# Will this change to a Trainium2 kernel pass its check?

The kernel runs 3 model parts in a row (tinystar, lstm, stablelm) on the 8 cores of one Trainium2 chip. It is written with Tile and Bass and kept as a source tree under src/, which a build step joins into one file. The check builds it, runs it in the instruction-level simulator with the race detector on, and compares the outputs with a reference. The source before the change passes.

## The change

~~~diff
--- a/src/tinystar/load.py
+++ b/src/tinystar/load.py
@@ -27,18 +27,16 @@
     for h, name in enumerate(("b_o", "b_down")):
         load(p.rows[l][0:1, h * D:(h + 1) * D], ins["tinystar_" + name][l:l + 1, :])
     s.done(lane, p.rows[l], p.other16[l])
-def first_columns(s, arena, c, p, l, bank, lane):
+def first_columns(s, arena, c, p, l, bank):
     nc = s.lanes.nc
     n = HEADS + 1
     ps = arena.bank16(bank)[:, 0:n]
-    s.pe.wait(lane, lane.n)
     k = s.pe.mark(nc.tensor.transpose(ps, p.vrows[l][:], c.ident[0:n, 0:n]))
     s.done(s.pe, p.vrows[l])
-    s.dve.wait(lane, lane.n)
     s.dve.mark(nc.vector.tensor_copy(p.vec[l][:, 0:G_M], p.vec16[l][:]))
     s.dve.wait(s.pe, k)
     s.dve.mark(nc.vector.tensor_scalar(p.vec[l][:, B_Q:B_KV], ps[:, 0:HEADS], SCALE, None, Alu.mult))
-    s.dve.mark(nc.vector.tensor_copy(p.vec[l][:, B_KV:B_KV + 1], ps[:, HEADS:n]))
+    s.give(bank, s.dve, s.dve.mark(nc.vector.tensor_copy(p.vec[l][:, B_KV:B_KV + 1], ps[:, HEADS:n])))
     s.done(s.dve, p.vec[l], p.vec16[l])
 def other_columns(s, p, l):
     s.dve.mark(s.lanes.nc.vector.tensor_copy(p.vec[l][:, G_M:B_Q], p.other16[l][:]))
@@ -49,7 +47,7 @@
     down = ins["tinystar_w_down"][l, :, :].rearrange("(b p k) n -> b p k n", p=P, k=KT)
     w_o = ins["tinystar_w_o"][l, :, :].rearrange("(u k e) n -> u e k n", u=2, e=E)
     run = RUN if l else LONG
-    loads = [p.slots.load(view("tinystar_w_q"), run), p.slots.halves(w_o[0], w_o[1], run)]
+    loads = [p.slots.load(view("tinystar_w_q")), p.slots.halves(w_o[0], w_o[1], run)]
     return loads + [p.slots.load(up[:, :, b * D:(b + 1) * D], run) for b in range(BLOCKS)] + [p.slots.load(down[b], run) for b in range(BLOCKS)]
 def loads(ins, p, l):
     return [key_value_weights(ins, p, l), *blocks(ins, p, l)]
--- a/src/tinystar/project.py
+++ b/src/tinystar/project.py
@@ -2,6 +2,7 @@
 from src.common.order import Section
 from src.common.types import P, Act, Alu
 from src.common.warm import warm
+from src.tinystar import load
 from src.tinystar.config import B_A, B_KV, B_Q, E, G_A, KT, PARTS, PER, ROWS, SCALE
 Q_BANKS = (4, 5, 1, 2, 3, 6)
 def round_off(s, p):
@@ -10,14 +11,17 @@
     s.dve.mark(s.lanes.nc.vector.tensor_tensor(low[:], p.x32[:], high[:], Alu.subtract))
     s.done(s.act, high, p.x32)
     s.done(s.dve, *p.x, p.x32)
-def normed(s, arena, c, p, l, gain, bias, x):
+def normed(s, arena, c, p, l, gain, bias, x, columns=None):
     vec = p.vec[l]
     ready = max(norm.centre(s, p.xn[:, part], x[:, part], p) for part in PARTS)
-    tiles = []
-    for h, (lane, ks) in enumerate(((s.dve, range(4)), (s.act, range(4, KT)))):
+    tiles, halves = [], ((s.dve, range(4)), (s.act, range(4, KT)))
+    ends = [norm.turn(s, c, 6 + h, arena.bank16(6 + h), [p.xn[:, k::KT] for k in ks], ready) for h, (_, ks) in enumerate(halves)]
+    if columns:
+        columns()
+        s.act.wait(s.dve, s.dve.n)
+    for h, (lane, ks) in enumerate(halves):
         ps = arena.bank16(6 + h)
-        n = norm.turn(s, c, 6 + h, ps, [p.xn[:, k::KT] for k in ks], ready)
-        lane.wait(s.pe, n)
+        lane.wait(s.pe, ends[h])
         for i, k in enumerate(ks):
             out = norm.scale(s, lane, p.ht[:, k, :], ps[:, i * P:(i + 1) * P], vec[:, gain + k:gain + k + 1], vec[:, bias + k:bias + k + 1])
             tiles.append((lane, out))
@@ -59,7 +63,8 @@
     norm.power(lanes, c, p)
     with Section(lanes, f"project{l}") as s:
         x = p.x32 if l else p.tokens
-        tiles = normed(s, arena, c, p, l, G_A, B_A, x)
+        columns = None if l else lambda: load.first_columns(s, arena, c, p, 0, 4)
+        tiles = normed(s, arena, c, p, l, G_A, B_A, x, columns)
         s.done(s.dve, p.mv, p.xn, x)
         keys_values(s, arena, p, l, tiles)
         s.done(s.pe, p.xn, c.ident)
--- a/src/tinystar/start.py
+++ b/src/tinystar/start.py
@@ -40,9 +40,7 @@
         s.done(s.pe, p.qt)
         norm.stats(s, [p.tokens[:, part] for part in PARTS], p, EPS)
         s.done(s.dve, p.tokens)
-        load.first_columns(s, arena, c, p, 0, 4, vectors)
-        s.done(s.pe, arena.pairs[2], c.ident)
-        s.done(s.dve, arena.pairs[2])
+        s.done(s.pe, c.ident)
         load.other_vectors(s, ins, p, 0, others)
         load.first_vectors(s, ins, p, 1, others)
         load.other_vectors(s, ins, p, 1, others)
@@ -55,9 +53,7 @@
     with Section(lanes, "vectors") as s:
         load.other_columns(s, p, 0)
         load.other_columns(s, p, 1)
-        load.first_columns(s, arena, c, p, 1, 5, Arrived())
+        load.first_columns(s, arena, c, p, 1, 5)
         s.done(s.pe, arena.pairs[2], c.ident)
         s.done(s.dve, arena.pairs[2])
-class Arrived:
-    n = 0
 
~~~

## Review

The diff moves first_columns for layer 0 from the start section into the project section, drops its two lane waits, and adds s.give on the bank. This look reads src/tinystar/start.py, whose hunks drop the vectors argument: what ordered the vector loads before the transpose, and which section held them?

~~~text
$ cat -n src/tinystar/start.py | sed -n '1,65p'
1	from src.common import moves, norm
2	from src.common.order import Section
3	from src.common.types import F32, P, Alu
4	from src.common.warm import warm
5	from src.tinystar import load
6	from src.tinystar.config import E, EPS, NEG, PARTS, ROWS
7	def gaps(nc, gap):
8	    for g in range(P // ROWS):
9	        nc.gpsimd.iota(gap[ROWS * g:ROWS * (g + 1), :], [[-128, 2], [-1, 8], [-8, 16]], base=0, channel_multiplier=8,
10	                       allow_small_or_imprecise_dtypes=True)
11	def rows_beyond(s, p):
12	    nc = s.lanes.nc
13	    s.dve.mark(nc.vector.memset(p.qt[E:P, :, :], 0.0))
14	    s.dve.mark(nc.vector.memset(p.kt[E:P, :, :], 1.0))
15	    s.dve.mark(nc.vector.memset(p.vt[:, :, E:], 1.0))
16	    s.done(s.dve, p.qt, p.kt, p.vt)
17	def masks(s, arena, c, p, gap):
18	    nc = s.lanes.nc
19	    s.dve.mark(nc.vector.tensor_scalar(gap[:], gap[:], c.core[:, 0:1], 0.0, Alu.add, Alu.is_ge))
20	    s.dve.wait_self()
21	    n = s.dve.mark(nc.vector.tensor_scalar(p.mask[:], gap[:], 1.0, -NEG, Alu.subtract, Alu.mult))
22	    s.pe.wait(s.dve, n)
23	    ps = arena.bank16(6)[:, 0:2 * P]
24	    n = moves.turn(s, c, ps, [p.mask[:, j * P:(j + 1) * P] for j in range(2)])
25	    moves.copy_after(s, s.act, p.maskt[:].rearrange("p j n -> p (j n)"), ps, (s.pe, n))
26	    s.done(s.dve, gap, p.mask, c.core)
27	    s.done(s.act, p.maskt, arena.pairs[3])
28	    s.done(s.pe, arena.pairs[3])
29	def run(lanes, arena, c, p, stream, ins, vectors, others):
30	    nc = lanes.nc
31	    gap = arena.region("act", skip=36 * 1024).take("gap", [P, 2 * P], F32)
32	    gaps(nc, gap)
33	    with Section(lanes, "start") as s:
34	        load.first_vectors(s, ins, p, 0, vectors, nc.scalar)
35	        stream.pump(s, 2)
36	        c.load_core(s)
37	        rows_beyond(s, p)
38	        s.pe.wait(s.dve, s.dve.n - 2)
39	        warm(s, arena, 0, c.ident[E:P, :], p.qt[E:P, 0, :], 8)
40	        s.done(s.pe, p.qt)
41	        norm.stats(s, [p.tokens[:, part] for part in PARTS], p, EPS)
42	        s.done(s.dve, p.tokens)
43	        load.first_columns(s, arena, c, p, 0, 4, vectors)
44	        s.done(s.pe, arena.pairs[2], c.ident)
45	        s.done(s.dve, arena.pairs[2])
46	        load.other_vectors(s, ins, p, 0, others)
47	        load.first_vectors(s, ins, p, 1, others)
48	        load.other_vectors(s, ins, p, 1, others)
49	    return gap
50	def later(lanes, arena, c, p, gap):
51	    with Section(lanes, "masks") as s:
52	        masks(s, arena, c, p, gap)
53	        s.done(s.pe, p.mask, c.ident)
54	def second_vectors(lanes, arena, c, p):
55	    with Section(lanes, "vectors") as s:
56	        load.other_columns(s, p, 0)
57	        load.other_columns(s, p, 1)
58	        load.first_columns(s, arena, c, p, 1, 5, Arrived())
59	        s.done(s.pe, arena.pairs[2], c.ident)
60	        s.done(s.dve, arena.pairs[2])
61	class Arrived:
62	    n = 0
~~~

In start.py line 34 loads the layer 0 vectors on a lane named vectors with nc.scalar, and line 43 waited on that lane through first_columns; Section start held both. This look reads src/common/order.py, imported at line 2 of start.py: what do Section, done, give, wait and mark do on entry and exit, and does anything there order a later section behind the vectors DMA?

~~~text
$ cat -n src/common/order.py | sed -n '1,80p'
1	class Lane:
2	    def __init__(self, engine, sem):
3	        self.engine, self.sem, self.n, self.seen = engine, sem, 0, {}
4	    def mark(self, inst, by=1):
5	        inst.then_inc(self.sem, by)
6	        self.n += by
7	        return self.n
8	    def wait(self, other, n):
9	        if n > self.seen.get(other, 0):
10	            self.engine.wait_ge(other.sem, n)
11	            self.seen[other] = n
12	    def wait_self(self):
13	        self.wait(self, self.n)
14	class Lanes:
15	    def __init__(self, tc, dmas):
16	        nc = tc.nc
17	        self.tc, self.nc = tc, nc
18	        self.spare = [tc.alloc_semaphore(f"dma{i}") for i in range(dmas)]
19	        self.pe = Lane(nc.tensor, tc.alloc_semaphore("lane_pe"))
20	        self.act = Lane(nc.scalar, tc.alloc_semaphore("lane_act"))
21	        self.dve = Lane(nc.vector, tc.alloc_semaphore("lane_dve"))
22	        self.pool = Lane(nc.gpsimd, tc.alloc_semaphore("lane_pool"))
23	        self.sp = Lane(nc.sync, None)
24	        self.dmas = []
25	    def dma(self):
26	        lane = Lane(None, self.spare.pop(0))
27	        self.dmas.append(lane)
28	        return lane
29	class Section:
30	    def __init__(self, lanes, name):
31	        self.lanes, self.name, self.keys, self.credits, self.arrivals = lanes, name, {}, {}, {}
32	        self.ends, self.hands, self.banks = {}, [], {}
33	        self.pe, self.act, self.dve, self.pool, self.sp = lanes.pe, lanes.act, lanes.dve, lanes.pool, lanes.sp
34	    def _all(self):
35	        return [self.pe, self.act, self.dve, self.pool, self.sp, *self.lanes.dmas]
36	    def __enter__(self):
37	        for lane in self._all():
38	            lane.n, lane.seen = 0, {}
39	        self.guard = self.lanes.tc.tile_critical(name=self.name, done=self.keys)
40	        self.guard.__enter__()
41	        return self
42	    def done(self, lane, *tensors):
43	        self.banks.update({(lane, t.name): (lane.n, t) for t in tensors if t.name.startswith("banks")})
44	        self.ends.setdefault(lane, {}).update((t.name, t) for t in tensors if not t.name.startswith("banks"))
45	    def hand(self, lane, *tensors, skip=0):
46	        self.hands.append((lane, lane.n + skip, tensors))
47	    def alone(self, c, lane, *tensors):
48	        self.hand(lane, *tensors)
49	        lane.mark(lane.engine.copy(c.spark[:], c.minus_half[:]) if lane is self.act else lane.engine.engine_nop())
50	    def early(self, lane, *tensors):
51	        lane.engine.clobber_nop([lane.engine.lower_ap(t[:]) for t in tensors])
52	    def give(self, what, lane, n=None):
53	        self.credits.setdefault(what, []).append((lane, lane.n if n is None else n))
54	    def claim(self, lane, *what):
55	        for one in what:
56	            for other, n in self.credits.pop(one, ()):
57	                lane.wait(other, n)
58	    def arrived(self, lane, tensor):
59	        for dma, n in self.arrivals.get(tensor.name, ()):
60	            lane.wait(dma, n)
61	    def load(self, lane, out, in_, *tensors, engine=None, run=None):
62	        cap = {"max_dma_last_dim": run} if run else {}
63	        n = lane.mark((engine or self.lanes.nc.sync).dma_start(out=out, in_=in_, **cap), 16)
64	        if tensors:
65	            self.done(lane, *tensors)
66	        return n
67	    def __exit__(self, *args):
68	        if args[0] is None:
69	            for (lane, _), (n, bank) in self.banks.items():
70	                self.keys.setdefault((lane.sem, n), []).append(bank[:])
71	            for lane, n, tensors in self.hands:
72	                self.keys.setdefault((lane.sem, min(n, lane.n)), []).extend(t[:] for t in tensors)
73	            for lane in self._all():
74	                if lane.n:
75	                    self.keys.setdefault((lane.sem, lane.n), []).extend(t[:] for t in self.ends.get(lane, {}).values())
76	        return self.guard.__exit__(*args)
~~~

order.py lines 36-41 and 67-76 show counts reset on entry and tensors released through keys of tile_critical; credits bind only where claim runs (lines 54-57). How Tile orders sections is not shown there. This look reads src/tinystar/project.py, which now runs first_columns: who uses and claims banks 4, 6 and 7, who reads vec, and which done calls cover the bank?

~~~text
$ cat -n src/tinystar/project.py | sed -n '1,80p'
1	from src.common import moves, norm
2	from src.common.order import Section
3	from src.common.types import P, Act, Alu
4	from src.common.warm import warm
5	from src.tinystar.config import B_A, B_KV, B_Q, E, G_A, KT, PARTS, PER, ROWS, SCALE
6	Q_BANKS = (4, 5, 1, 2, 3, 6)
7	def round_off(s, p):
8	    high, low = p.x
9	    s.dve.wait(s.act, moves.copy(s, s.act, high[:], p.x32[:]))
10	    s.dve.mark(s.lanes.nc.vector.tensor_tensor(low[:], p.x32[:], high[:], Alu.subtract))
11	    s.done(s.act, high, p.x32)
12	    s.done(s.dve, *p.x, p.x32)
13	def normed(s, arena, c, p, l, gain, bias, x):
14	    vec = p.vec[l]
15	    ready = max(norm.centre(s, p.xn[:, part], x[:, part], p) for part in PARTS)
16	    tiles = []
17	    for h, (lane, ks) in enumerate(((s.dve, range(4)), (s.act, range(4, KT)))):
18	        ps = arena.bank16(6 + h)
19	        n = norm.turn(s, c, 6 + h, ps, [p.xn[:, k::KT] for k in ks], ready)
20	        lane.wait(s.pe, n)
21	        for i, k in enumerate(ks):
22	            out = norm.scale(s, lane, p.ht[:, k, :], ps[:, i * P:(i + 1) * P], vec[:, gain + k:gain + k + 1], vec[:, bias + k:bias + k + 1])
23	            tiles.append((lane, out))
24	    return tiles
25	def chain(s, out, weights, p, tiles):
26	    for k in range(KT):
27	        s.pe.wait(*tiles[k])
28	        last = s.lanes.nc.tensor.matmul(out, lhsT=weights(k), rhs=p.ht[:, k, :], start=k == 0, stop=k == KT - 1)
29	    return s.pe.mark(last)
30	def keys_values(s, arena, p, l, tiles):
31	    out = arena.bank(0)[:, 0:P]
32	    n = chain(s, out, lambda k: p.wkv[l][:, k, :], p, tiles)
33	    s.dve.wait(s.pe, n)
34	    s.dve.mark(s.lanes.nc.vector.tensor_scalar(p.kv[:], out, p.vec[l][:, B_KV:B_KV + 1], None, Alu.add))
35	    s.hand(s.dve, p.kv)
36	    s.done(s.dve, arena.pairs[0])
37	    s.done(s.pe, p.wkv[l], arena.pairs[0])
38	def queries(s, arena, p, l, w, tiles):
39	    nc = s.lanes.nc
40	    for n, bank in enumerate(Q_BANKS):
41	        out = arena.bank(bank)[:, 0:P]
42	        s.claim(s.pe, bank)
43	        ready = chain(s, out, lambda k: w[:, k, n * P:(n + 1) * P], p, tiles)
44	        for half, lane in enumerate((s.act, s.dve)):
45	            h, rows = 2 * n + half, slice(half * E, (half + 1) * E)
46	            dst = p.qt[0:E, h // PER, :].rearrange("p (m h i) -> p m h i", h=PER, i=ROWS)[:, :, h % PER, :]
47	            src, bias = out[rows].rearrange("p (m i) -> p m i", i=ROWS), p.vec[l][rows, B_Q + h:B_Q + h + 1]
48	            lane.wait(s.pe, ready)
49	            if half:
50	                lane.mark(nc.vector.tensor_scalar(dst, src, SCALE, bias, Alu.mult, Alu.add))
51	            else:
52	                lane.mark(nc.scalar.activation(dst, src, Act.Identity, bias=bias, scale=SCALE))
53	            s.give(bank, lane)
54	            s.done(lane, arena.pairs[bank // 2])
55	    s.done(s.pe, p.ht, *arena.pairs)
56	    s.done(s.dve, p.qt, p.vec[l])
57	    s.done(s.act, p.qt, p.vec[l])
58	def run(lanes, arena, c, p, l):
59	    norm.power(lanes, c, p)
60	    with Section(lanes, f"project{l}") as s:
61	        x = p.x32 if l else p.tokens
62	        tiles = normed(s, arena, c, p, l, G_A, B_A, x)
63	        s.done(s.dve, p.mv, p.xn, x)
64	        keys_values(s, arena, p, l, tiles)
65	        s.done(s.pe, p.xn, c.ident)
66	        w = p.slots.take()
67	        queries(s, arena, p, l, w, tiles)
68	        if l:
69	            round_off(s, p)
70	        s.claim(s.pe, 5)
71	        warm(s, arena, 5, c.ident[:], w[:, 0, 0:512], 10)
72	        p.slots.free(s, w)
73	        c.table(s, Act.Exp)
74	        s.done(s.dve, p.ht, p.rstd)
75	        s.done(s.act, p.ht)
~~~

The earlier looks left open how norm.turn, norm.scale and norm.centre wait and mark. This look reads src/common/norm.py, called by normed in the diff: which bank claims does turn make, and would the wait of the act lane on the dve lane added in normed be met by marks ahead of it?

~~~text
$ cat -n src/common/norm.py | sed -n '1,70p'
1	from contextlib import nullcontext
2	from src.common import moves
3	from src.common.types import Act, Alu
4	def stats(s, chunks, p, eps):
5	    for i, x in enumerate(chunks):
6	        s.dve.mark(s.lanes.nc.vector.bn_stats(p.st[:, i, :], x))
7	    finish_stats(s, p, eps)
8	def finish_stats(s, p, eps):
9	    nc = s.lanes.nc
10	    s.dve.wait_self()
11	    s.dve.mark(nc.vector.bn_aggr(p.mv[:], p.st[:]))
12	    s.dve.wait_self()
13	    s.dve.mark(nc.vector.tensor_scalar(p.rstd[:], p.mv[:, 1:2], eps, None, Alu.add))
14	    s.hand(s.dve, p.rstd, p.st, p.mv)
15	def power(lanes, c, p, send=None):
16	    with lanes.tc.issue_after(send.ins) if send is not None else nullcontext():
17	        lanes.nc.gpsimd.tensor_tensor(p.rstd[:], p.rstd[:], c.minus_half[:], Alu.pow)
18	def centre(s, out, x, p):
19	    return s.dve.mark(s.lanes.nc.vector.tensor_scalar(out, x, p.mv[:, 0:1], p.rstd[:, 0:1], Alu.subtract, Alu.mult))
20	def turn(s, c, bank, ps, tiles, ready):
21	    s.claim(s.pe, bank)
22	    s.pe.wait(s.dve, ready)
23	    return moves.turn(s, c, ps, tiles)
24	def scale(s, lane, out, ps, gain, bias):
25	    nc = s.lanes.nc
26	    if lane is s.dve:
27	        return lane.mark(nc.vector.tensor_scalar(out, ps, gain, bias, Alu.mult, Alu.add))
28	    return lane.mark(nc.scalar.activation(out, ps, Act.Identity, bias=bias, scale=gain))
~~~

norm.py lines 18-23 have centre and turn: the act wait is on dve marks already issued, so no cycle shows there; scale at lines 24-28 reads gain and bias on dve without a self wait, while finish_stats lines 10-13 uses wait_self. This look reads load.py: which lanes load vrows and vec16, with which done, and how are the slots loads issued?

~~~text
$ cat -n src/tinystar/load.py | sed -n '1,60p'
1	import concourse.bass as bass
2	from src.common.stream import LONG, RUN, Load
3	from src.common.types import P, Alu
4	from src.tinystar.config import B_A, B_KV, B_M, B_Q, B_UP, BLOCKS, D, E, G_A, G_M, HEADS, KT, SCALE
5	def first(s, ins, c, p, lane):
6	    view = ins["tinystar_x"].rearrange("(i c) d -> i c d", c=8)[:, bass.ds(c.pid, 1), :]
7	    return s.load(lane, p.tokens[:], view.rearrange("i c d -> i (c d)"), p.tokens)
8	def key_value_weights(ins, p, l):
9	    view = lambda name: ins[name][l, :, :].rearrange("(p k) n -> p k n", k=KT)
10	    return Load(p.wkv[l], (p.wkv[l][:, :, 0:E], view("tinystar_w_k")), (p.wkv[l][:, :, E:P], view("tinystar_w_v")))
11	def first_vectors(s, ins, p, l, lane, engine=None):
12	    load = lambda out, in_: s.load(lane, out, in_, engine=engine)
13	    for at, name in ((G_A, "g_a"), (B_A, "b_a")):
14	        load(p.vec16[l][:, at:at + KT], ins["tinystar_" + name][l, :].rearrange("(p k) -> p k", k=KT))
15	    heads = ins["tinystar_b_q"][l, :].rearrange("(h e) -> h e", e=E)
16	    for h, name in enumerate(("b_k", "b_v")):
17	        cols = slice(h * E, (h + 1) * E)
18	        load(p.vrows[l][0:HEADS, cols], heads)
19	        load(p.vrows[l][HEADS:HEADS + 1, cols], ins["tinystar_" + name][l:l + 1, :])
20	    s.done(lane, p.vrows[l], p.vec16[l])
21	def other_vectors(s, ins, p, l, lane):
22	    load = lambda out, in_: s.load(lane, out, in_)
23	    for at, name in ((G_M, "g_m"), (B_M, "b_m")):
24	        load(p.other16[l][:, at - G_M:at - G_M + KT], ins["tinystar_" + name][l, :].rearrange("(p k) -> p k", k=KT))
25	    up = ins["tinystar_b_up"][l, :].rearrange("(b p k) -> p b k", p=P, k=KT)
26	    load(p.other16[l][:, B_UP - G_M:].rearrange("p (b k) -> p b k", k=KT), up)
27	    for h, name in enumerate(("b_o", "b_down")):
28	        load(p.rows[l][0:1, h * D:(h + 1) * D], ins["tinystar_" + name][l:l + 1, :])
29	    s.done(lane, p.rows[l], p.other16[l])
30	def first_columns(s, arena, c, p, l, bank, lane):
31	    nc = s.lanes.nc
32	    n = HEADS + 1
33	    ps = arena.bank16(bank)[:, 0:n]
34	    s.pe.wait(lane, lane.n)
35	    k = s.pe.mark(nc.tensor.transpose(ps, p.vrows[l][:], c.ident[0:n, 0:n]))
36	    s.done(s.pe, p.vrows[l])
37	    s.dve.wait(lane, lane.n)
38	    s.dve.mark(nc.vector.tensor_copy(p.vec[l][:, 0:G_M], p.vec16[l][:]))
39	    s.dve.wait(s.pe, k)
40	    s.dve.mark(nc.vector.tensor_scalar(p.vec[l][:, B_Q:B_KV], ps[:, 0:HEADS], SCALE, None, Alu.mult))
41	    s.dve.mark(nc.vector.tensor_copy(p.vec[l][:, B_KV:B_KV + 1], ps[:, HEADS:n]))
42	    s.done(s.dve, p.vec[l], p.vec16[l])
43	def other_columns(s, p, l):
44	    s.dve.mark(s.lanes.nc.vector.tensor_copy(p.vec[l][:, G_M:B_Q], p.other16[l][:]))
45	    s.done(s.dve, p.vec[l], p.other16[l])
46	def blocks(ins, p, l):
47	    view = lambda name: ins[name][l, :, :].rearrange("(p k) n -> p k n", k=KT)
48	    up = view("tinystar_w_up")
49	    down = ins["tinystar_w_down"][l, :, :].rearrange("(b p k) n -> b p k n", p=P, k=KT)
50	    w_o = ins["tinystar_w_o"][l, :, :].rearrange("(u k e) n -> u e k n", u=2, e=E)
51	    run = RUN if l else LONG
52	    loads = [p.slots.load(view("tinystar_w_q"), run), p.slots.halves(w_o[0], w_o[1], run)]
53	    return loads + [p.slots.load(up[:, :, b * D:(b + 1) * D], run) for b in range(BLOCKS)] + [p.slots.load(down[b], run) for b in range(BLOCKS)]
54	def loads(ins, p, l):
55	    return [key_value_weights(ins, p, l), *blocks(ins, p, l)]
~~~

project.py showed queries claiming banks at line 42 and every pair released by pe at line 55. The columns in load.py are indexed by names from config. This grep asks for the values of G_A, B_A, G_M, B_Q, B_KV, LONG and RUN, and where the slots load and halves functions take a run argument: is the default uncapped?

~~~text
$ grep -rnE 'G_M\b|B_KV\b|\bLONG\b|\bRUN\b|def load\b|def load\(|def halves|vec16|vrows|second_vectors|start\.run|start\.later' src
src/tinystar/layers.py:4:    gap = start.run(lanes, arena, c, p, stream, ins, *vectors)
src/tinystar/layers.py:9:            start.later(lanes, arena, c, p, gap)
src/tinystar/layers.py:12:            start.second_vectors(lanes, arena, c, p)
src/tinystar/config.py:13:G_A, B_A, G_M, B_M, B_UP, B_Q, B_KV = 0, 6, 12, 18, 24, 36, 48
src/tinystar/start.py:54:def second_vectors(lanes, arena, c, p):
src/tinystar/project.py:5:from src.tinystar.config import B_A, B_KV, B_Q, E, G_A, KT, PARTS, PER, ROWS, SCALE
src/tinystar/project.py:34:    s.dve.mark(s.lanes.nc.vector.tensor_scalar(p.kv[:], out, p.vec[l][:, B_KV:B_KV + 1], None, Alu.add))
src/tinystar/plan.py:3:from src.tinystar.config import B_Q, D, E, G_M, GROUPS, JT, KT, LAYERS, UT, VECTORS
src/tinystar/plan.py:42:        self.vrows = [const.take(f"ts_vrows{l}", [VECTORS - B_Q, P], BF16) for l in range(LAYERS)]
src/tinystar/plan.py:43:        self.vec16 = [const.take(f"ts_vec16{l}", [P, G_M], BF16) for l in range(LAYERS)]
src/tinystar/plan.py:44:        self.other16 = [const.take(f"ts_other16{l}", [P, B_Q - G_M], BF16) for l in range(LAYERS)]
src/tinystar/ffn.py:5:from src.tinystar.config import B_M, B_UP, BLOCKS, D, EPS, G_M, KT, PARTS, UT
src/tinystar/ffn.py:86:        normed(s, arena, c, p, l, G_M, B_M, p.x32)
src/tinystar/load.py:2:from src.common.stream import LONG, RUN, Load
src/tinystar/load.py:4:from src.tinystar.config import B_A, B_KV, B_M, B_Q, B_UP, BLOCKS, D, E, G_A, G_M, HEADS, KT, SCALE
src/tinystar/load.py:14:        load(p.vec16[l][:, at:at + KT], ins["tinystar_" + name][l, :].rearrange("(p k) -> p k", k=KT))
src/tinystar/load.py:18:        load(p.vrows[l][0:HEADS, cols], heads)
src/tinystar/load.py:19:        load(p.vrows[l][HEADS:HEADS + 1, cols], ins["tinystar_" + name][l:l + 1, :])
src/tinystar/load.py:20:    s.done(lane, p.vrows[l], p.vec16[l])
src/tinystar/load.py:23:    for at, name in ((G_M, "g_m"), (B_M, "b_m")):
src/tinystar/load.py:24:        load(p.other16[l][:, at - G_M:at - G_M + KT], ins["tinystar_" + name][l, :].rearrange("(p k) -> p k", k=KT))
src/tinystar/load.py:26:    load(p.other16[l][:, B_UP - G_M:].rearrange("p (b k) -> p b k", k=KT), up)
src/tinystar/load.py:35:    k = s.pe.mark(nc.tensor.transpose(ps, p.vrows[l][:], c.ident[0:n, 0:n]))
src/tinystar/load.py:36:    s.done(s.pe, p.vrows[l])
src/tinystar/load.py:38:    s.dve.mark(nc.vector.tensor_copy(p.vec[l][:, 0:G_M], p.vec16[l][:]))
src/tinystar/load.py:40:    s.dve.mark(nc.vector.tensor_scalar(p.vec[l][:, B_Q:B_KV], ps[:, 0:HEADS], SCALE, None, Alu.mult))
src/tinystar/load.py:41:    s.dve.mark(nc.vector.tensor_copy(p.vec[l][:, B_KV:B_KV + 1], ps[:, HEADS:n]))
src/tinystar/load.py:42:    s.done(s.dve, p.vec[l], p.vec16[l])
src/tinystar/load.py:44:    s.dve.mark(s.lanes.nc.vector.tensor_copy(p.vec[l][:, G_M:B_Q], p.other16[l][:]))
src/tinystar/load.py:51:    run = RUN if l else LONG
src/common/stream.py:2:RUN, LONG = 512, 1536
src/common/stream.py:18:    def load(self, view, run=RUN):
src/common/stream.py:21:        return Load(t, *split(t[:], view, 1 if run == RUN else 2), run=run)
src/common/stream.py:22:    def halves(self, low, high, run=RUN):
src/common/stream.py:23:        load, n = self.load(low), 1 if run == RUN else 2
src/common/order.py:61:    def load(self, lane, out, in_, *tensors, engine=None, run=None):
src/build.py:158:def load(name):
src/stablelm/config.py:5:RUN = 4 * E
src/stablelm/plan.py:2:from src.stablelm.config import BATCH, CHUNK, GROUPS, HALF, HEADS, KT, OWN, PER, ROT, RUN
src/stablelm/plan.py:21:        self.raw = [keys.take(f"sl_raw{i}", [P, CHUNK, RUN], BF16) for i in range(BATCH // CHUNK)]
(42 lines in all)
~~~

norm.py lines 10-13 wait on the dve lane's own count between dependent dve instructions, and the change puts dve writes of vec directly ahead of dve reads in scale. This grep in docs asks whether two instructions of one engine are ordered by program order alone for the race detector, or need a semaphore wait.

~~~text
$ grep -rnE '(same engine|same-engine|program order|in.order|pipelin|race detector|wait_self)' docs
(library or docs, not printed)
~~~

The grep pointed to docs/trainium-docs/engines/02-vector-engine.md lines 313-354, which bear on two dve instructions in a row. config.py line 13 puts G_A and B_A within vec columns 0 to G_M, the first copy of first_columns. This look reads what makes a dve instruction held.

~~~text
$ cat -n docs/trainium-docs/engines/02-vector-engine.md | sed -n '311,360p'
(library or docs, not printed)
~~~

The detector's own rule for such a pair is open. This grep in lib asks where it decides same-engine pairs and whether an intervening instruction counts.

~~~text
$ grep -rnE '(same.engine|RaceDetect|race_detect|in.order engine|intervening|held\(|implicit.*order|program order)' lib/concourse
(library or docs, not printed)
~~~

The previous grep named race_detector.pyi, class RaceDetector at line 112, without giving the rule for pairs on one engine. This grep in docs asks for text on what the detector reports for one engine's read after write.

~~~text
$ grep -rnE '([Rr]ace detector.*(engine|wait|semaphore)|(engine|wait|semaphore).*[Rr]ace detector|[Rr]ead-after-write|\bRAW\b|unwaited)' docs
(library or docs, not printed)
~~~

load.py line 20 releases vrows and vec16 on the DMA lane at the end of section start. layers.py, named by the grep, holds the order of start, project, later and second_vectors. In which order do the vectors section and the project sections stand there?

~~~text
$ cat -n src/tinystar/layers.py | sed -n '1,40p'
1	from src.tinystar import attend, ffn, project, start
2	from src.tinystar.config import LAYERS
3	def run(lanes, arena, c, p, stream, exchange, ins, vectors, y, tail, keys):
4	    gap = start.run(lanes, arena, c, p, stream, ins, *vectors)
5	    for l in range(LAYERS):
6	        project.run(lanes, arena, c, p, l)
7	        exchange.gather(p.kvall[l][:], p.kv[:])
8	        if l == 0:
9	            start.later(lanes, arena, c, p, gap)
10	        attend.run(lanes, arena, c, p, l, stream, (14, 16)[l])
11	        if l == 0:
12	            start.second_vectors(lanes, arena, c, p)
13	        beside = (lambda s: attend.clear(s, p)) if l == 0 else lambda s: keys.turn(s, 14)
14	        if l == 0:
15	            ffn.run(lanes, arena, c, p, l, stream, exchange, (1, 1, 0), beside)
16	        else:
17	            ffn.run(lanes, arena, c, p, l, stream, exchange, (2, 3, 0), beside, y, tail)
~~~

order.py line 39 passes keys to tile_critical as done, and how a later section is made to wait for those keys is still open: does Tile, at the entry of a critical section, wait for the DMA lane semaphore on tiles the section reads, such as vrows and vec16? This grep asks for the text of tile_critical in docs.

~~~text
$ grep -rnE tile_critical docs
(library or docs, not printed)
~~~

The last lines showed that project for layer 0 runs before the vectors section (layers.py lines 5-12), and that Tile leaves the order among the instructions of one section's body to the kernel, also on one engine (docs/trainium-docs/programming-models/02-tile.md). The detector's own rule for one engine stayed unread. Does the unwaited dve read of vec[0] fire?

## Verdict

1. The change moves layer 0's first_columns from section start into project0, after both turns, drops its DMA waits, and loads w_q with the default run.
2. Before, the dve lane wrote vec[0] in start and released it at that section's end (order.py 73-75); project0 read it in a later section.
3. Vector loads: load.py 20 releases vrows and vec16 on the DMA lane, through the done keys of section start; that Tile makes the reads in project0 wait for them is a guess. Likely closed.
4. Bank 4: give now records the last dve read; project.py 42 claims bank 4 before the query matmul, and line 55 releases the pairs for pe. Closed.
5. Deadlock: act waits on dve marks already issued, dve waits on transpose k, and before that the section's own lines make pe wait only on ready. No cycle in these lines.
6. w_q: the default is RUN (stream.py 18), which alters the split; the pump's counting was not read, so this stays open but weighs little.
7. Weightiest: the dve copy writes vec[0] columns 0 to 11; scale on dve (norm.py 27) then reads gain G_A = 0 and bias B_A = 6. Behind columns(), normed makes act wait for dve, but not dve for itself; the dve wait on ends[0] is skipped because k is later, and k covers only centre. Tile adds no waits here, and norm.py 10-13 uses wait_self for such pairs. Two dve instructions intervene, but the detector likely still reports the unordered pair.

Forecast: data race.

## The check

~~~text
tile_stack_tinystar_lstm_stablelm.py: 35 modules, 1711 lines
E   concourse.bass_interp.WorkerRaceCondition: Worker process crashed during simulation: 1 (exit code 1), 2 (exit code 1), 3 (exit code 1), 4 (exit code 1), 5 (exit code 1), 6 (exit code 1), 7 (exit code 1), 8 (exit code 1)
E   Worker 1 raised bass_rust.RaceCondition: Single-core race (core 0)
E   READ(timed_kernel/ts_vec0_135) without proper synchronization with prior op WRITE(timed_kernel/ts_vec0_135) which is DVE instruction #17, but this READ is only synchronized with DVE instructions through #16.
E   Prior Instruction I-382 : DVE TensorCopy wait:S[dma12]>=96 out=[dt.float32@timed_kernel/ts_vec0_135_set:[[49, 128], [1, 12]]] in=[dt.bfloat16@timed_kernel/ts_vec160_131_set:[[12, 128], [1, 12]]]  update:S[lane_dve]++1 layer=timed_kernel
E   Current Instruction I-387 : DVE TensorScalarPtr out=[dt.bfloat16@timed_kernel/ts_ht_101_set:[[768, 128], [1, 128]]] in=[dt.bfloat16@banks67_set:[[2048, 128], [1, 128]], dt.float32@timed_kernel/ts_vec0_135_set:[[49, 128], [1, 1]], dt.float32@timed_kernel/ts_vec0_135_set+6:[[49, 128], [1, 1]]] op0=AluOpType.mult reverse0=False op1=AluOpType.add reverse1=False apply_transpose=False is_tensor_scalar_addr=False is_scalar_tensor_tensor=False is_tensor_tensor_scan=False negate_second_output=False  update:S[lane_dve]++1 layer=timed_kernel
E   Prior WRITE AP: PhysicalAccessPattern(ap=[[49, 128], [1, 12]], offset=0, dtype=dt.float32, dynamic_ap_info=None, memref='timed_kernel/ts_vec0_135', memsetref='timed_kernel/ts_vec0_135_set', shape_register=None, bass_ap=None)
E   Current READ AP: PhysicalAccessPattern(ap=[[49, 128], [1, 1]], offset=0, dtype=dt.float32, dynamic_ap_info=None, memref='timed_kernel/ts_vec0_135', memsetref='timed_kernel/ts_vec0_135_set', shape_register=None, bass_ap=None)
E   Shadow view of prior WRITE:63
E   Shadow view of current READ:87
E   Prior Instruction Traceback:
E     File "test_sim_stack_tinystar_lstm_stablelm.py", line 1161, in test_tile_stack_tinystar_lstm_stablelm
E       _rtest()
E     File "test_sim_stack_tinystar_lstm_stablelm.py", line 867, in test_tile_stack_tinystar_lstm_stablelm
E       _ret = tile_stack_tinystar_lstm_stablelm_kernel(tc, ins, outs)
E     File "src/main.py:10, in tile_stack_tinystar_lstm_stablelm_kernel
E       schedule__run(tc, ins, outs)
E     File "src/schedule.py:51, in schedule__run
E       tinystar_layers__run(lanes, arena, c, ts, stream, exchange, ins, vectors, ls.y0, hand_over, keys)
E     File "src/tinystar/layers.py:6, in tinystar_layers__run
E       tinystar_project__run(lanes, arena, c, p, l)
E     File "src/tinystar/project.py:67, in tinystar_project__run
E       tiles = tinystar_project__normed(s, arena, c, p, l, tinystar_config__G_A, tinystar_config__B_A, x, columns)
E     File "src/tinystar/project.py:20, in tinystar_project__normed
E       columns()
E     File "src/tinystar/project.py:66, in <lambda>
E       columns = None if l else lambda: tinystar_load__first_columns(s, arena, c, p, 0, 4)
E     File "src/tinystar/load.py:36, in tinystar_load__first_columns
E       s.dve.mark(nc.vector.tensor_copy(p.vec[l][:, 0:tinystar_config__G_M], p.vec16[l][:]))
E   Current Instruction Traceback:
E     File "test_sim_stack_tinystar_lstm_stablelm.py", line 1161, in test_tile_stack_tinystar_lstm_stablelm
E       _rtest()
E     File "test_sim_stack_tinystar_lstm_stablelm.py", line 867, in test_tile_stack_tinystar_lstm_stablelm
E       _ret = tile_stack_tinystar_lstm_stablelm_kernel(tc, ins, outs)
E     File "src/main.py:10, in tile_stack_tinystar_lstm_stablelm_kernel
E       schedule__run(tc, ins, outs)
E     File "src/schedule.py:51, in schedule__run
E       tinystar_layers__run(lanes, arena, c, ts, stream, exchange, ins, vectors, ls.y0, hand_over, keys)
E     File "src/tinystar/layers.py:6, in tinystar_layers__run
E       tinystar_project__run(lanes, arena, c, p, l)
E     File "src/tinystar/project.py:67, in tinystar_project__run
...
E     File "src/common/norm.py:27, in common_norm__scale
E       return lane.mark(nc.vector.tensor_scalar(out, ps, gain, bias, common_types__Alu.mult, common_types__Alu.add))
E   caused by RuntimeError: in instruction I-387: OpDebugInfo(OpDebugInfoData { op_name: None, tensorizer_id: None, filename: Some("tile_stack_tinystar_lstm_stablelm.py"), lineno: Some(307), bass_funcname: Some("common_norm__scale"), kernel_name: Some("test_tile_stack_tinystar_lstm_stablelm:timed_kernel"), 
E   (The other workers' errors are in this exception's `raised`, and on stderr.)
1 failed
~~~

## Finding the cause

The check answered yes: the race detector names the unwaited dve read of ts_vec0 in scale, and I-382 waits on dma12 for 96, so the vector loads are ordered ahead of that copy. This patch puts a wait of dve on its own count behind columns() in normed: does the check then pass?

The detector names I-382, the DVE TensorCopy of load.py line 36 that writes ts_vec0 columns 0 to 11, and I-387, the DVE TensorScalarPtr of norm.py line 27 that reads columns 0 and 6 of it. The write is DVE instruction 17, and the read is synchronized only through 16. The change moved first_columns(…, 0, 4) out of section start, whose end released vec[0] to the later section, into columns() at project.py line 20. Right behind it act waits for dve, but dve does not wait for its own count. The wait of dve on ends[0] is skipped by the seen count, since k came later on pe, and k follows only the centre marks, not the copy. Tile leaves the order among the instructions of one section's body to the kernel, so no wait orders the DVE write and the DVE read.

~~~diff
--- a/src/tinystar/project.py
+++ b/src/tinystar/project.py
@@ -19,6 +19,7 @@
     if columns:
         columns()
         s.act.wait(s.dve, s.dve.n)
+        s.dve.wait_self()
     for h, (lane, ks) in enumerate(halves):
         ps = arena.bank16(6 + h)
         lane.wait(s.pe, ends[h])
~~~

The check likely passes. With dve waiting for its own count after columns(), the scale reads of vec[0] follow all three writes of first_columns, as act already does. The wait is on marks already issued ahead on dve, so it cannot block by itself. A second fault hidden behind this one remains possible in the w_q load split.

~~~text
tile_stack_tinystar_lstm_stablelm.py: 35 modules, 1712 lines
Relative error of output 0 in the simulator: 4.566e-03
Relative error of output 1 in the simulator: 4.888e-03
Relative error of output 2 in the simulator: 5.971e-03
1 passed
~~~

## Why

The change moves first_columns for layer 0 from section start into section project0. Its tensor_copy (load.py line 36) writes columns 0 to 11 of ts_vec0 on DVE, and scale (norm.py line 27) then reads columns 0 and 6 on DVE. The new wait holds act, not DVE, for lane_dve; the DVE wait on ends[0] is skipped, since DVE already waited for the later k. By docs/trainium-docs/programming-models/02-tile.md, the kernel itself orders the instructions of one tile_critical body, also on one engine. RaceCondition names the write as DVE instruction 17 and the read as synchronized through 16; adding only s.dve.wait_self() after columns() made the check pass.

In these runs, this write and scale's DVE read raced in one section without that wait, and held with it or, in the source before, with the write in an earlier section.

Read before the verdict: src/tinystar/start.py:1-65, src/common/order.py:1-80, src/tinystar/project.py:1-80, src/common/norm.py:1-70, src/tinystar/load.py:1-60, docs/trainium-docs/engines/02-vector-engine.md:311-360, src/tinystar/layers.py:1-40.
